# Will this change to a Trainium2 kernel pass its check?

The kernel runs 3 model parts in a row (pythia1b, helium, granmoe) on the 8 cores of one Trainium2 chip. It is written with Tile and Bass and kept as a source tree under src/, which a build step joins into one file. The check builds it, runs it in the instruction-level simulator with the race detector on, and compares the outputs with a reference. The source before the change passes.

## The change

~~~diff
--- a/src/granmoe/project.py
+++ b/src/granmoe/project.py
@@ -1,19 +1,24 @@
 from src.common.exchange import arrival
 from src.common.kit import ALU
 from src.common.norms import inverse_root
-from src.common.shapes import CORES, P
+from src.common.shapes import CORES, HALF, P
 from src.granmoe.config import PAIRS, PAST, SEQS, TILES, WIDTH
 def by_group(ap):
     return ap.rearrange("p g (r a) -> p r a g", a=2)
 def clear(k):
     k.pool.memset(k.a["g_x"], 0.0)
     k.cleared = k.settle("pool", k.pool.memset(k.a["g_mix"], 0.0))
+def keep_residual(k):
+    k.hold(k.pool, arrival(k, "y0"), arrival(k, "y1"))
+    for j in range(2):
+        k.kept = k.done("pool", k.pool.tensor_copy(k.a["y_last"][:, j], k.a[f"recv_y{j}"][:, 0:4, HALF - SEQS :]))
 def inputs(k, bank):
     k.bank(bank)
+    k.hold(k.pe, k.kept)
     out = k.a.f32(bank, P, TILES * SEQS)
     for j in range(2):
         lane = out.rearrange("p (i j t) -> p j i t", i=4, j=2)[:, j]
-        k.pe.matmul(lane, k.a["ident"], k.a[f"recv_y{j}"][:, 0:4, 168:192], start=j == 0, stop=False, skip_group_check=True)
+        k.pe.matmul(lane, k.a["ident"], k.a["y_last"][:, j], start=j == 0, stop=False, skip_group_check=True)
     k.hold(k.pe, arrival(k, "x"))
     for r in range(CORES):
         last = k.pe.matmul(out, k.a["ident"], k.a["recv_x"][:, r, :], start=False, stop=r == CORES - 1, skip_group_check=True)
--- a/src/helium/plan.py
+++ b/src/helium/plan.py
@@ -17,7 +17,8 @@
     ("send_x", "const", 5632, (P, 192), BF16, "hdown", "decode"),
     ("recv_h0", "act", 27648, (P, 8, HALF), BF16, "hdown", "decode"),
     ("recv_h1", "act", 30720, (P, 8, HALF), BF16, "hdown", "decode"),
-    ("recv_x", "w1", 22528, (P, 8, 192), BF16, "hdown", "decode"),
+    ("recv_x", "act", 6144, (P, 8, 192), BF16, "hdown", "decode"),
+    ("y_last", "const", 6016, (P, 2, 4, 24), BF16, "gate_up", "decode"),
     ("own_h", "act", 14336, (P, 2, HALF), BF16, "decode", "decode"),
     ("piece_h", "w1", 25600, (96, 2, OWN), BF16, "decode", "decode"),
     ("rows_h0", "w1", 0, (96, 2048), BF16, "hdown", "final"),
--- a/src/pythia1b/plan.py
+++ b/src/pythia1b/plan.py
@@ -26,8 +26,8 @@
     ("send_b", "act", 21504, (P, TILES, HALF), BF16, "down_b", "down_a"),
     ("recv_b0", "act", 27648, (P, 8, HALF), BF16, "front", "down_a"),
     ("recv_b1", "act", 30720, (P, 8, HALF), BF16, "front", "down_a"),
-    ("recv_y0", "act", 6144, (P, 8, HALF), BF16, "down_b", "decode"),
-    ("recv_y1", "act", 9216, (P, 8, HALF), BF16, "down_b", "decode"),
+    ("recv_y0", "act", 6144, (P, 8, HALF), BF16, "down_b", "gate_up"),
+    ("recv_y1", "act", 9216, (P, 8, HALF), BF16, "down_b", "gate_up"),
     ("send_early", "w1", 56832, (P, TILES, EARLY), BF16, "down_b", "hdown"),
     ("recv_early", "act", 16896, (P, 8, 2 * EARLY), BF16, "down_b", "hdown"),
     ("send_late", "w1", 26624, (P, TILES, LATE), BF16, "hdown", "decode"),
--- a/src/schedule.py
+++ b/src/schedule.py
@@ -60,19 +60,20 @@
     k.stream.feed(rest, arrival(k, "y1"), sent(k, "y1"), k.keys_read)
     second.down_early(k, range(0, 16, 2))
     second.send_early(k)
+    project.keep_residual(k)
     prepare.load_library(k)
     h_body.squares(k, 0)
     h_body.squares(k, 1)
 def layer_two(k):
     h_body.inputs(k)
+    exchange.signal(k, "read", k.kept, *k.squared, k.h_in_ready[1, 7])
     h_body.gate_and_up(k)
     exchange.signal(k, "gated", k.gate_up_done)
     prepare.clear_parts(k)
     h_body.down_first(k)
-    gated = arrival(k, "gated")
+    exchange.gather(k, "x", k.a["send_x"], k.a["recv_x"], k.shared, arrival(k, "read"))
     jobs = [row_transfer(k.a["piece_b"][:, n, :], k.a["rows_b"][:, n]) for n in range(2)]
-    exchange.to_root(k, [exchange.Job("rows_b", jobs, (*k.pieces_b, gated))])
-    exchange.gather(k, "x", k.a["send_x"], k.a["recv_x"], k.shared, gated)
+    exchange.to_root(k, [exchange.Job("rows_b", jobs, (*k.pieces_b, arrival(k, "gated")))])
     h_body.early_rows(k)
     take(h_body.down_lane(k, 0))
     h_body.send_lane(k, 0)
~~~

## Review

The change moves recv_x to the act region at 6144, over recv_y0, adds the tile y_last and a signal named read. src/common/exchange.py holds signal, gather, to_root and arrival. Which semaphores, queues and counts do these use, and who waits on them?

~~~text
$ cat -n src/common/exchange.py | sed -n '1,69p'
1	from typing import NamedTuple
2	from concourse.libnrt import PhysicalAddress
3	from concourse.replica_groups import get_dma_mask_from_physical, logical_to_physical_core_id
4	from src.common.order import Mark
5	from src.common.shapes import CORES, OWN
6	NODE_CORES, ALL_ENGINES = 128, 16
7	class Port:
8	    def __init__(self, k, name):
9	        self.arrived, self.sent = (k.tc.alloc_semaphore(f"{kind}_{name}") for kind in ("arrived", "sent"))
10	        self.total, self.own = 0, k.pool.remote_dma_broadcast_local_sem_inc
11	def _open(k, name, after):
12	    port = k.ports[name] = Port(k, name)
13	    k.hold(k.pool, *after)
14	    return port
15	def _send(k, name, out, in_, after, **pattern):
16	    port = _open(k, name, after)
17	    inst = k.pool.remote_dma_broadcast_einops(out, in_, port.arrived, port.sent, **pattern)
18	    port.total = inst.ins.remote_sem_inc()
19	class Job(NamedTuple):
20	    name: str
21	    transfers: list
22	    after: tuple
23	    from_root: bool = True
24	def to_root(k, jobs):
25	    ports = [Port(k, job.name) for job in jobs]
26	    for port, job in zip(ports, jobs):
27	        senders = range(0 if job.from_root else 1, CORES)
28	        port.total, port.own = sum(_engines(r) for r in senders) * len(job.transfers), ALL_ENGINES * len(job.transfers)
29	        k.ports[job.name] = port
30	    for arm in k.pool.switch_core_id(n=NODE_CORES):
31	        rank = arm.logical % CORES
32	        root = PhysicalAddress.from_phys(logical_to_physical_core_id(arm.logical - rank))
33	        mask = get_dma_mask_from_physical(arm.pa.phys, root.phys)
34	        assert mask.bit_count() == _engines(rank)
35	        for port, job in zip(ports, jobs):
36	            for mark in job.after:
37	                k.pool.wait_ge(mark.sem, mark.value)
38	            sent = 0
39	            if rank or job.from_root:
40	                for to, source in job.transfers:
41	                    k.pool.remote_dma(to(rank), source, port.arrived, port.sent, root.pnc, root.rid, mask)
42	                    sent += _engines(rank)
43	            if rank:
44	                k.pool.sem_inc(port.arrived, port.total)
45	            if sent < port.own:
46	                k.pool.sem_inc(port.sent, port.own - sent)
47	def all_sent(k):
48	    for name in k.ports:
49	        k.hold(k.pool, sent(k, name))
50	def _engines(rank):
51	    return ALL_ENGINES if rank < CORES // 2 else 8
52	def arrival(k, name):
53	    return Mark(k.ports[name].arrived, k.ports[name].total, None)
54	def sent(k, name):
55	    return Mark(k.ports[name].sent, k.ports[name].own, None)
56	def signal(k, name, *after):
57	    port = _open(k, name, after)
58	    inst = k.pool.remote_sem_update_broadcast(port.arrived, port.sent)
59	    port.total = inst.ins.remote_sem_inc()
60	def scatter(k, name, send, recv, *after):
61	    _send(k, name, recv, send, after, rearrange="R p S t -> S p R t")
62	def lane_of(ap, lane):
63	    return ap.rearrange("p (i j) t -> p j i t", j=2)[:, lane]
64	def both_lanes(ap):
65	    return ap.rearrange("p (i j) t -> p i (j t)", j=2)
66	def gather(k, name, mine, every, *after):
67	    _send(k, name, every, mine, after, repeat="R p f -> S p R f")
68	def row_transfer(piece, rows):
69	    return lambda rank: rows[:, rank * OWN : (rank + 1) * OWN], piece
~~~

src/common/order.py is likely the home of hold and done used by keep_residual. What do those calls wait for and on which engine?

~~~text
$ cat -n src/common/order.py | sed -n '1,71p'
1	from typing import NamedTuple
2	ENGINES = ("pe", "act", "dve", "pool", "sp")
3	class Mark(NamedTuple):
4	    sem: object
5	    value: int
6	    section: str | None
7	class Count:
8	    def __init__(self, k, name, step=1):
9	        self.k, self.sem, self.step, self.value = k, k.tc.alloc_semaphore(name), step, 0
10	    def mark(self, inst):
11	        inst.then_inc(self.sem, self.step)
12	        self.value += self.step
13	        return self.now()
14	    def now(self):
15	        return Mark(self.sem, self.value, self.k.section.name)
16	class Bank:
17	    def __init__(self, number):
18	        self.number, self.free = number, ()
19	class Section:
20	    def __init__(self, k, name, ends):
21	        self.k, self.name, self.ends, self.finished = k, name, ends, {}
22	    def finish(self, names, *marks):
23	        for name in names.split():
24	            self.finished[name] = marks
25	    def __enter__(self):
26	        k = self.k
27	        assert k.section is None
28	        k.section, k.seen = self, {}
29	        for count in k.all_counts():
30	            count.value = 0
31	        for bank in k.banks:
32	            bank.free = ()
33	        k.a.touched.clear()
34	        k.loaded.clear()
35	        self.done = {}
36	        k.tc.no_sync_barrier()
37	        self.critical = k.tc.tile_critical(name=self.name, done=self.done)
38	        self.critical.__enter__()
39	        return self
40	    def __exit__(self, kind, value, trace):
41	        k = self.k
42	        if kind is None:
43	            self.list_done()
44	        k.section = None
45	        stop = self.critical.__exit__(kind, value, trace)
46	        if kind is None:
47	            k.tc.no_sync_barrier()
48	        return stop
49	    def list_done(self):
50	        k = self.k
51	        ends = [k.counts[name].now() for name in self.ends if k.counts[name].value]
52	        lists = {(m.sem, m.value): [] for marks in self.finished.values() for m in marks}
53	        free = {f"bank{b.number}": b.free for b in k.banks}
54	        for name in sorted(k.a.touched):
55	            marks = self.finished.get(name) or free.get(name) or ends
56	            for mark in marks:
57	                assert mark.section == self.name, f"{name}: finished at a mark of section {mark.section}"
58	                lists.setdefault((mark.sem, mark.value), []).append(k.a.whole(name))
59	        for c in k.all_counts():
60	            if c.value:
61	                lists.setdefault((c.sem, c.value), [])
62	        self.done.update(lists)
63	def hold(k, engine, marks):
64	    for mark in marks:
65	        if mark is None:
66	            continue
67	        assert mark.section in (None, k.section.name), f"a mark of section {mark.section} is waited for in {k.section.name}"
68	        key = (id(engine), id(mark.sem))
69	        if k.seen.get(key, 0) < mark.value:
70	            engine.wait_ge(mark.sem, mark.value)
71	            k.seen[key] = mark.value
~~~

The lines show that signal holds pool, and that gather then writes remote recv_x. One hazard is a late recv_y0 reader missed by read. Which lines of src touch these names and marks?

~~~text
$ grep -rnE 'recv_y|recv_\{|"y0"|"y1"|recv_x|send_x|y_last|k\.squared|h_in_ready|k\.kept|k\.shared' src
src/schedule.py:60:    k.stream.feed(rest, arrival(k, "y1"), sent(k, "y1"), k.keys_read)
src/schedule.py:75:    exchange.gather(k, "x", k.a["send_x"], k.a["recv_x"], k.shared, gated)
src/pythia1b/plan.py:29:    ("recv_y0", "act", 6144, (P, 8, HALF), BF16, "down_b", "decode"),
src/pythia1b/plan.py:30:    ("recv_y1", "act", 9216, (P, 8, HALF), BF16, "down_b", "decode"),
src/pythia1b/second.py:33:    exchange.gather(k, f"y{lane}", k.a["own_b"][:, lane, :], k.a[f"recv_y{lane}"], folded, arrival(k, f"part_b{lane}"))
src/pythia1b/second.py:39:    exchange.scatter(k, "part_early", both_lanes(k.a["send_early"]), k.a["recv_early"], k.now("act"), arrival(k, "y1"))
src/granmoe/project.py:16:        k.pe.matmul(lane, k.a["ident"], k.a[f"recv_y{j}"][:, 0:4, 168:192], start=j == 0, stop=False, skip_group_check=True)
src/granmoe/project.py:19:        last = k.pe.matmul(out, k.a["ident"], k.a["recv_x"][:, r, :], start=False, stop=r == CORES - 1, skip_group_check=True)
src/helium/down.py:20:        k.shared = k.done(name, copy(k.a["send_x"][:, 24 * d : 24 * d + 24], out[:, FIRST:]))
src/helium/body.py:11:    k.h_in_ready = {}
src/helium/norm.py:10:        y, gain = k.a[f"recv_y{lane}"][:, i, :], k.a["gains"][:, GAIN_H + 2 * i + lane : GAIN_H + 2 * i + lane + 1]
src/helium/norm.py:11:        k.h_in_ready[lane, i] = k.done("dve", k.dve.tensor_scalar(k.a[f"h_in{lane}"][:, i, :], y, gain, None, ALU.mult))
src/helium/norm.py:14:    k.squared += (k.done("act", k.act.activation(k.a["h_sq"][:, lane], k.a[f"recv_y{lane}"], ACT.Square)),)
src/helium/norm.py:17:    k.hold(k.dve, *k.squared)
src/helium/plan.py:17:    ("send_x", "const", 5632, (P, 192), BF16, "hdown", "decode"),
src/helium/plan.py:20:    ("recv_x", "w1", 22528, (P, 8, 192), BF16, "hdown", "decode"),
src/helium/gate_up.py:16:    k.hold(k.pe, k.h_in_ready[lane, i], loaded)
~~~

The schedule places h_body.inputs before the new signal. A second hazard is a mark that does not cover all readers. What do inputs, squares and down_first wait for and issue?

~~~text
$ cat -n src/helium/body.py | sed -n '1,51p'
1	from src.common import exchange
2	from src.common.exchange import arrival, sent
3	from src.common.fold import to_rows
4	from src.common.shapes import EARLY
5	from src.helium import down, gate_up, norm
6	from src.pythia1b import finish
7	DOWN_BANKS = (0, 1, 2, 3)
8	def squares(k, lane):
9	    norm.squares(k, lane, sent(k, "part_b0"), sent(k, "part_b1"))
10	def inputs(k):
11	    k.h_in_ready = {}
12	    for lane in range(2):
13	        norm.scale_input(k, lane)
14	    norm.add_squares(k)
15	def gate_and_up(k):
16	    k.joined, k.gated = [None] * 7, [None] * 7
17	    k.act.preload_act_table_set("natural_log_exp_and_others")
18	    filled = gate_up.together(k, (0, 1, 2))
19	    norm.root(k, 1)
20	    k.act.preload_act_table_set("silu_and_others")
21	    gate_up.scale(k, 0, filled)
22	    gate_up.scale(k, 1, filled)
23	    for f in range(4):
24	        gate_up.join(k, f)
25	        if f == 0:
26	            halves = [(slice(96 * n, 96 * n + 96), k.a["piece_b"][:, n, :]) for n in range(2)]
27	            k.pieces_b = to_rows(k, k.a["own_b"], halves, 7, ("dve", "dve"), k.folded_b)
28	        gate_up.scale(k, f + 2, filled if f == 0 else gate_up.single(k, f + 2))
29	    gate_up.join(k, 4)
30	    gate_up.join(k, 5)
31	    gate_up.scale(k, 6, gate_up.single(k, 6))
32	    gate_up.join(k, 6)
33	    k.gate_up_done = k.now("pe")
34	def down_first(k):
35	    for d in range(3):
36	        down.product(k, d, DOWN_BANKS[d], range(6))
37	    opened = finish.residual(k, "early", 4)
38	    for d in range(8):
39	        bank = DOWN_BANKS[d % 4]
40	        down.keep_part(k, d, bank, down.product(k, d, bank, range(6, 7) if d < 3 else range(7)), "act")
41	    k.folded_early = finish.fold_early(k, 4, opened)
42	def down_lane(k, lane):
43	    for n, d in enumerate(range(8 + lane, 16, 2)):
44	        bank = DOWN_BANKS[n % 4]
45	        down.keep_part(k, d, bank, down.product(k, d, bank, range(7)), "dve" if n % 2 else "act")
46	        yield
47	def send_lane(k, lane):
48	    send = exchange.lane_of(k.a["send_h"], lane)
49	    exchange.scatter(k, f"part_h{lane}", send, k.a[f"recv_h{lane}"], k.now("act"), k.now("dve"), arrival(k, "gated"))
50	def early_rows(k):
51	    (k.piece_early,) = to_rows(k, k.a["own_early"], [(slice(0, EARLY), k.a["piece_early"])], 5, ("act",), k.folded_early)
~~~

Third hazard: bytes shared with another live tile. Which rows of the first plan lie at act 6144 and const 6016, and in which phases?

~~~text
$ cat -n src/pythia1b/plan.py | sed -n '1,60p'
1	from src.common.arena import BF16, F32
2	from src.common.shapes import EARLY, HALF, LATE, OWN, P, T, TILES
3	BUFFERS = [
4	    ("x", "w1", 0, (P, 3, 2048), BF16, "front", "front"),
5	    ("w_v", "w1", 12288, (P, 2, 2048), BF16, "front", "qk"),
6	    ("w_q", "w1", 20480, (P, 2, 2048), BF16, "front", "qk"),
7	    ("w_k", "w1", 28672, (P, 2, 2048), BF16, "front", "qk"),
8	    ("h_a", "w1", 36864, (P, TILES, T), BF16, "front", "qk"),
9	    ("h_m", "w1", 49280, (P, TILES, T), BF16, "front", "up"),
10	    ("w_up", "w2", 0, (P, 2, 8192), BF16, "front", "up"),
11	    ("w_o", "w3", 0, (P, 2, 2048), BF16, "front", "decode"),
12	    ("w_down", "w3", 8192, (P, 8, 2048), BF16, "front", "decode"),
13	    ("hid_b", "act", 0, (P, 8, HALF), BF16, "attend", "down_b"),
14	    ("hid_a", "act", 3072, (P, 8, HALF), BF16, "up", "decode"),
15	    ("q_t", "act", 6144, (P, 2, T), BF16, "qk", "attend"),
16	    ("k_t", "act", 7680, (P, 2, T), BF16, "qk", "attend"),
17	    ("trig_raw", "act", 9216, (48, 2, 8, 32), BF16, "front", "front"),
18	    ("junk", "act", 12288, (P, 2048), BF16, "front", "front"),
19	    ("v_r", "act", 13824, (P, 3, OWN), BF16, "qk", "attend"),
20	    ("probs", "act", 11520, (P, 3, T), BF16, "attend", "attend"),
21	    ("probs_t", "act", 9216, (P, 3, T), BF16, "attend", "attend"),
22	    ("mix_t", "act", 15360, (P, 2, T), BF16, "attend", "decode"),
23	    ("rope_tab", "act", 16896, (64, 2, T), BF16, "front", "attend"),
24	    ("rope_tmp", "act", 18432, (64, 2, T), F32, "attend", "attend"),
25	    ("x_own", "act", 66176, (P, 3, OWN), BF16, "front", "decode"),
26	    ("send_b", "act", 21504, (P, TILES, HALF), BF16, "down_b", "down_a"),
27	    ("recv_b0", "act", 27648, (P, 8, HALF), BF16, "front", "down_a"),
28	    ("recv_b1", "act", 30720, (P, 8, HALF), BF16, "front", "down_a"),
29	    ("recv_y0", "act", 6144, (P, 8, HALF), BF16, "down_b", "decode"),
30	    ("recv_y1", "act", 9216, (P, 8, HALF), BF16, "down_b", "decode"),
31	    ("send_early", "w1", 56832, (P, TILES, EARLY), BF16, "down_b", "hdown"),
32	    ("recv_early", "act", 16896, (P, 8, 2 * EARLY), BF16, "down_b", "hdown"),
33	    ("send_late", "w1", 26624, (P, TILES, LATE), BF16, "hdown", "decode"),
34	    ("recv_late", "w1", 42496, (P, 8, 2 * LATE), BF16, "hdown", "decode"),
35	    ("own_b", "const", 4096, (P, 2, HALF), BF16, "down_b", "decode"),
36	    ("own_early", "const", 4864, (P, 2, EARLY), BF16, "hdown", "decode"),
37	    ("fold_tmp", "act", 12288, (P, 2, 2 * EARLY), F32, "down_b", "decode"),
38	    ("piece_b", "act", 67712, (96, 2, OWN), BF16, "gate_up", "hdown"),
39	    ("piece_early", "w1", 37376, (P, OWN), BF16, "hdown", "decode"),
40	    ("piece_late", "w1", 37888, (LATE, OWN), BF16, "decode", "decode"),
41	    ("rows_b", "w1", 14336, (96, 2, 2048), BF16, "hdown", "final"),
42	    ("rows_early", "w1", 28672, (P, 2048), BF16, "hdown", "final"),
43	    ("rows_late", "w1", 32768, (LATE, 2048), BF16, "hdown", "final"),
44	    ("gains", "const", 0, (P, 88), F32, "front", "final"),
45	    ("rows_ln", "const", 4096, (8, 1024), BF16, "front", "front"),
46	    ("rows_rms", "const", 6144, (12, OWN), BF16, "front", "front"),
47	    ("rows_qk", "const", 352, (2, OWN), BF16, "front", "front"),
48	    ("rows_up", "act", 18432, (1, 1024), BF16, "front", "front"),
49	    ("rows_out", "act", 68736, (3, OWN), BF16, "front", "decode"),
50	    ("pick_biases", "act", 69248, (3, P), BF16, "front", "decode"),
51	    ("bias", "const", 928, (P, 20), F32, "front", "final"),
52	    ("stats", "const", 1024, (P, 2, 4, 6), F32, "front", "front"),
53	    ("moments", "const", 1312, (P, 2, 2), F32, "front", "front"),
54	    ("norm_scale", "const", 1344, (P, 3), F32, "front", "front"),
55	    ("act_sums", "const", 1376, (P, 4), F32, "front", "front"),
56	    ("row_max", "const", 1408, (P, 3, 2), F32, "front", "down_a"),
57	    ("row_sum", "const", 1440, (P, 3, 2), F32, "front", "down_a"),
58	]
59	GAIN_A, BIAS_A, GAIN_M, BIAS_M, GAIN_H, GAIN_G = 0, 16, 32, 48, 64, 80
60	B_Q, B_K, B_V, B_O, B_DOWN, B_UP, B_OUT = 0, 2, 4, 6, 8, 10, 18
~~~

The diff gives src/helium/plan.py rows for recv_x and y_last. Which other rows of that plan share act 6144 or const 6016, and in which phases?

~~~text
$ cat -n src/helium/plan.py | sed -n '1,25p'
1	from src.common.arena import BF16, F32
2	from src.common.shapes import HALF, OWN, P, TILES
3	from src.helium.config import HIDDEN
4	BUFFERS = [
5	    ("w_gate", "w1", 0, (P, 8, 2 * HIDDEN), BF16, "attend", "gate_up"),
6	    ("h_up_lo", "w1", 28160, (P, 6, 2 * HIDDEN), BF16, "attend", "gate_up"),
7	    ("h_up_hi", "w1", 49280, (P, 2, 2 * HIDDEN), BF16, "down_b", "gate_up"),
8	    ("h_down", "w2", 0, (P, 7, 2048), BF16, "down_b", "hdown"),
9	    ("h_sq", "act", 21504, (P, 2, 8, HALF), BF16, "gate_up", "gate_up"),
10	    ("h_in0", "act", 27648, (P, 8, HALF), BF16, "gate_up", "gate_up"),
11	    ("h_in1", "act", 30720, (P, 8, HALF), BF16, "gate_up", "gate_up"),
12	    ("h_hid", "act", 0, (P, 7, HALF), BF16, "gate_up", "hdown"),
13	    ("h_root", "act", 14336, (P, HALF), F32, "gate_up", "gate_up"),
14	    ("h_tmp0", "act", 33792, (P, 2, HALF), F32, "gate_up", "gate_up"),
15	    ("h_tmp1", "act", 35328, (P, 2, HALF), F32, "gate_up", "gate_up"),
16	    ("send_h", "act", 21504, (P, TILES, HALF), BF16, "hdown", "decode"),
17	    ("send_x", "const", 5632, (P, 192), BF16, "hdown", "decode"),
18	    ("recv_h0", "act", 27648, (P, 8, HALF), BF16, "hdown", "decode"),
19	    ("recv_h1", "act", 30720, (P, 8, HALF), BF16, "hdown", "decode"),
20	    ("recv_x", "w1", 22528, (P, 8, 192), BF16, "hdown", "decode"),
21	    ("own_h", "act", 14336, (P, 2, HALF), BF16, "decode", "decode"),
22	    ("piece_h", "w1", 25600, (96, 2, OWN), BF16, "decode", "decode"),
23	    ("rows_h0", "w1", 0, (96, 2048), BF16, "hdown", "final"),
24	    ("rows_h1", "w1", 4096, (96, 2048), BF16, "hdown", "final"),
25	]
~~~

The plan rows put recv_x at act 6144 in hdown, right on recv_y0 until gate_up, and y_last at const 6016 over rows_rms of the front phase. What do done and settle in src/common/kit.py signal, and when?

~~~text
$ cat -n src/common/kit.py | sed -n '1,39p'
1	from itertools import islice
2	from concourse import mybir
3	from src.common.order import ENGINES, Bank, Count, Section, hold
4	from src.common.stream import Stream
5	ALU = mybir.AluOpType
6	ACT = mybir.ActivationFunctionType
7	class Kit:
8	    def __init__(self, tc, arena, ins, outs):
9	        self.tc, self.nc, self.a, self.ins, self.outs = tc, tc.nc, arena, ins, outs
10	        self.pe, self.act, self.dve = tc.nc.tensor, tc.nc.scalar, tc.nc.vector
11	        self.pool, self.sp = tc.nc.gpsimd, tc.nc.sync
12	        self.counts = {name: Count(self, "count_" + name) for name in ENGINES}
13	        self.banks = [Bank(b) for b in range(8)]
14	        self.section, self.seen = None, {}
15	        self.stream = Stream(self)
16	        self.small = {name: Count(self, "small_" + name, step=16) for name in ("gains", "trig", "biases", "rest")}
17	        self.loaded, self.ports, self.squared = {}, {}, ()
18	    def all_counts(self):
19	        return [*self.counts.values(), *self.stream.slots, *self.small.values()]
20	    def open(self, name, ends=("pe", "act", "dve")):
21	        return Section(self, name, ends)
22	    def hold(self, engine, *marks):
23	        hold(self, engine, marks)
24	    def done(self, engine, inst):
25	        return self.counts[engine].mark(inst)
26	    def settle(self, engine, inst):
27	        mark = self.done(engine, inst)
28	        self.hold(getattr(self, engine), mark)
29	        return mark
30	    def now(self, engine):
31	        return self.counts[engine].now()
32	    def bank(self, number):
33	        self.hold(self.pe, *self.banks[number].free)
34	        self.banks[number].free = ()
35	    def release(self, number, *marks):
36	        self.banks[number].free += marks
37	def take(steps, n=99):
38	    for _ in islice(steps, n):
39	        pass
~~~

The search shows that norm.py reads recv_y0 and recv_y1 at lines 10 and 14 and sets k.squared. Which arrivals do these reads wait for, and does h_in_ready[1, 7] come last on its engine?

~~~text
$ cat -n src/helium/norm.py | sed -n '1,29p'
1	from src.common.exchange import arrival
2	from src.common.kit import ACT, ALU
3	from src.common.norms import inverse_root
4	from src.common.shapes import CORES, HALF, P
5	from src.helium.config import WIDTH
6	from src.pythia1b.plan import GAIN_H
7	def scale_input(k, lane):
8	    k.hold(k.dve, arrival(k, f"y{lane}"))
9	    for i in range(CORES):
10	        y, gain = k.a[f"recv_y{lane}"][:, i, :], k.a["gains"][:, GAIN_H + 2 * i + lane : GAIN_H + 2 * i + lane + 1]
11	        k.h_in_ready[lane, i] = k.done("dve", k.dve.tensor_scalar(k.a[f"h_in{lane}"][:, i, :], y, gain, None, ALU.mult))
12	def squares(k, lane, *free):
13	    k.hold(k.act, arrival(k, f"y{lane}"), *free)
14	    k.squared += (k.done("act", k.act.activation(k.a["h_sq"][:, lane], k.a[f"recv_y{lane}"], ACT.Square)),)
15	def add_squares(k):
16	    sq = k.a["h_sq"]
17	    k.hold(k.dve, *k.squared)
18	    k.settle("dve", k.dve.tensor_tensor(sq[:, 0], sq[:, 0], sq[:, 1], ALU.add))
19	    k.settle("dve", k.dve.tensor_tensor(sq[:, 0, 0:4], sq[:, 0, 0:4], sq[:, 0, 4:8], ALU.add))
20	    k.square_sums = k.done("dve", k.dve.tensor_tensor(sq[:, 0, 0:2], sq[:, 0, 0:2], sq[:, 0, 2:4], ALU.add))
21	def root(k, bank):
22	    k.bank(bank)
23	    k.hold(k.pe, k.square_sums)
24	    out = k.a.f32(bank, P, HALF)
25	    for r in range(2):
26	        last = k.pe.matmul(out, k.a["ones"], k.a["h_sq"][:, 0, r, :], start=r == 0, stop=r == 1)
27	    k.hold(k.act, k.done("pe", last))
28	    k.root_ready = inverse_root(k, k.a["h_root"], out, WIDTH, k.a["eps"])
29	    k.release(bank, k.root_ready)
~~~

The norm.py lines order h_in_ready[1, 7] last among the dve reads and k.squared holds both act reads; order.py counts cover earlier increments. The search shows k.shared set at down.py line 20 from send_x writes. Fourth hazard: pool now waits for it before rows_b. Which d and which engine set it, and how are down products ordered?

~~~text
$ cat -n src/helium/down.py | sed -n '1,23p'
1	from src.common.shapes import HALF, P
2	from src.helium.config import HID_TILES, tile_rows
3	FIRST = 168
4	def product(k, d, bank, hidden):
5	    i, j = divmod(d, 2)
6	    if hidden[0] == 0:
7	        k.bank(bank)
8	    out = k.a.f32(bank, P, HALF)
9	    for f in hidden:
10	        k.hold(k.pe, k.loaded[f"h_down{f}"], k.joined[f])
11	        rows = tile_rows(f)
12	        cols = k.a["h_down"][:rows, f, :].rearrange("p (i q j) -> p i j q", i=8, j=2)[:, i, j, :]
13	        last = k.pe.matmul(out, cols, k.a["h_hid"][:rows, f, :], start=f == 0, stop=f == HID_TILES - 1)
14	    return k.done("pe", last)
15	def keep_part(k, d, bank, filled, name):
16	    engine, copy = (k.dve, k.dve.tensor_copy) if name == "dve" else (k.act, k.act.copy)
17	    out = k.a.f32(bank, P, HALF)
18	    k.hold(engine, filled)
19	    if d < 8:
20	        k.shared = k.done(name, copy(k.a["send_x"][:, 24 * d : 24 * d + 24], out[:, FIRST:]))
21	    kept = k.done(name, copy(k.a["send_h"][:, d, :], out))
22	    k.release(bank, kept)
23	    return kept
~~~

The plans show rows_rms at const 6144 as a neighbour of y_last; a further table may lie in src/common. Which rows use the const zone, and which lines touch rows_rms?

~~~text
$ grep -rnE '"const"|rows_rms|SEQS =|SEQS,|HALF,? ?.*=|PADDED.*=|BUFFERS' src
src/main.py:20:    plans = (consts.BUFFERS, p_plan.BUFFERS, h_plan.BUFFERS, g_plan.BUFFERS)
src/common/arena.py:7:ZONES = {"const": (0, 6656), "w1": (6656, 61568), "w2": (68224, 32768), "w3": (100992, 40960), "act": (141952, 70400)}
src/common/consts.py:8:BUFFERS = [
src/common/consts.py:9:    ("ident", "const", 1856, (P, P), BF16, "front", "final"),
src/common/consts.py:10:    ("ones", "const", 2112, (P, P), BF16, "front", "final"),
src/common/consts.py:11:    ("causal", "const", 2368, (P, P), BF16, "front", "final"),
src/common/consts.py:12:    ("turn", "const", 2624, (64, 64), BF16, "front", "final"),
src/common/consts.py:13:    ("eps", "const", 2752, (P, 1), F32, "front", "final"),
src/common/consts.py:14:    ("eps_ln", "const", 2784, (P, 1), F32, "front", "final"),
src/common/vectors.py:8:    "rows_rms": (("helium_g_m", 0), ("granmoe_g_a", 8)),
src/common/vectors.py:53:    _transposed(k, "rows_rms", 12, 2, rms)
src/common/shapes.py:5:HALF = 192
src/common/store.py:11:    _rows(k, k.outs[0][HALF:, :].rearrange("(n p) d -> p n d", p=96), k.a["rows_b"])
src/common/store.py:22:        k.act.dma_start(out=k.outs[2][:, 256 * i : 256 * i + 256], in_=k.a["g_out"][PADDED * i : PADDED * i + SEQS, :])
src/pythia1b/plan.py:3:BUFFERS = [
src/pythia1b/plan.py:35:    ("own_b", "const", 4096, (P, 2, HALF), BF16, "down_b", "decode"),
src/pythia1b/plan.py:36:    ("own_early", "const", 4864, (P, 2, EARLY), BF16, "hdown", "decode"),
src/pythia1b/plan.py:44:    ("gains", "const", 0, (P, 88), F32, "front", "final"),
src/pythia1b/plan.py:45:    ("rows_ln", "const", 4096, (8, 1024), BF16, "front", "front"),
src/pythia1b/plan.py:46:    ("rows_rms", "const", 6144, (12, OWN), BF16, "front", "front"),
src/pythia1b/plan.py:47:    ("rows_qk", "const", 352, (2, OWN), BF16, "front", "front"),
src/pythia1b/plan.py:51:    ("bias", "const", 928, (P, 20), F32, "front", "final"),
src/pythia1b/plan.py:52:    ("stats", "const", 1024, (P, 2, 4, 6), F32, "front", "front"),
src/pythia1b/plan.py:53:    ("moments", "const", 1312, (P, 2, 2), F32, "front", "front"),
src/pythia1b/plan.py:54:    ("norm_scale", "const", 1344, (P, 3), F32, "front", "front"),
src/pythia1b/plan.py:55:    ("act_sums", "const", 1376, (P, 4), F32, "front", "front"),
src/pythia1b/plan.py:56:    ("row_max", "const", 1408, (P, 3, 2), F32, "front", "down_a"),
src/pythia1b/plan.py:57:    ("row_sum", "const", 1440, (P, 3, 2), F32, "front", "down_a"),
src/granmoe/config.py:1:SEQS = 24
src/granmoe/config.py:14:PADDED = 32
src/granmoe/project.py:5:from src.granmoe.config import PAIRS, PAST, SEQS, TILES, WIDTH
src/granmoe/plan.py:3:from src.granmoe.config import COLUMNS, HEAD, LANES, NEW, PADDED, PAIRS, ROWS, SEQS, TILES
src/granmoe/plan.py:5:BUFFERS = [
src/granmoe/plan.py:6:    ("k_past", "act", 36864, (ROWS, SEQS, LANES * HEAD), BF16, "front", "down_b"),
src/granmoe/plan.py:7:    ("v_stage", "act", 36864, (ROWS, SEQS, LANES * HEAD), BF16, "down_a", "decode"),
src/granmoe/plan.py:19:    ("g_trig", "const", 3264, (P, 2, 32), BF16, "front", "final"),
src/granmoe/plan.py:20:    ("row_trig", "const", 1472, (1, 2, 32), BF16, "front", "front"),
src/granmoe/plan.py:21:    ("parity", "const", 2816, (P, PAIRS, 2, 2), F32, "front", "final"),
src/granmoe/plan.py:22:    ("pick_new", "const", 3008, (NEW + 1, P), BF16, "front", "final"),
src/granmoe/plan.py:23:    ("g_x", "const", 3392, (P, TILES, PADDED), BF16, "up", "decode"),
(46 lines in all)
~~~

The const search names rows_rms at vectors.py lines 8 and 53, whose bytes 6144 to 6656 meet y_last at 6016 plus 384. Which engines write and read rows_rms, and before which marks?

~~~text
$ cat -n src/common/vectors.py | sed -n '1,75p'
1	from concourse import bass
2	from src.common.kit import ALU
3	from src.common.shapes import OWN, P, T
4	from src.pythia1b.plan import B_DOWN, B_K, B_O, B_OUT, B_Q, B_UP, B_V
5	GAINS = {"rows_ln": (("g_a", 0), ("b_a", 2), ("g_m", 4), ("b_m", 6))}
6	OTHERS = {
7	    "rows_up": (("b_up", 0),), "rows_out": (("b_v", 0), ("b_o", 1), ("b_down", 2)), "rows_qk": (("b_q", 0), ("b_k", 1)),
8	    "rows_rms": (("helium_g_m", 0), ("granmoe_g_a", 8)),
9	}
10	def _rows(k, groups):
11	    for to, rows in groups.items():
12	        tile = k.a[to]
13	        for name, first in rows:
14	            v = k.ins[name if "helium" in name or "granmoe" in name else "pythia1b_" + name].rearrange("(r c) -> r c", c=tile.shape[1])
15	            yield tile[first : first + v.shape[0], :], v
16	def load_gains(k):
17	    for out, in_ in _rows(k, GAINS):
18	        k.small["gains"].mark(k.act.dma_start(out=out, in_=in_))
19	def load_small(k):
20	    for n, name in enumerate(("cos", "sin")):
21	        v = k.ins["pythia1b_" + name].rearrange("(p j) e -> p j e", j=8)
22	        k.small["trig"].mark(k.sp.dma_start(out=k.a["trig_raw"][:, n], in_=v))
23	    for out, in_ in _rows(k, OTHERS):
24	        k.small["biases"].mark(k.sp.dma_start(out=out, in_=in_))
25	    for n, name in enumerate(("cos", "sin")):
26	        k.small["biases"].mark(k.sp.dma_start(out=k.a["row_trig"][:, n, :], in_=k.ins["granmoe_" + name][:, :]))
27	def load_own(k):
28	    rank = k.sp.partition_id()
29	    k.is_root = rank < 1
30	    own = k.ins["pythia1b_x"][:, bass.ds(rank * OWN, OWN)].rearrange("(n p) d -> p n d", p=P)
31	    k.small["rest"].mark(k.sp.dma_start(out=k.a["x_own"], in_=own))
32	def _transposed(k, name, rows, lanes, out):
33	    source = k.a[name].rearrange("r (q j) -> r j q", j=lanes)
34	    for j in range(lanes):
35	        last = k.pe.transpose(out[:, j, :rows], source[:, j, :], k.a["ident"][:rows, :rows])
36	    return last
37	def transpose_gains(k):
38	    k.bank(3)
39	    k.hold(k.pe, k.small["gains"].now())
40	    ln = k.a.bf16(3, P, 64).rearrange("p (j r) -> p j r", j=8)
41	    k.hold(k.act, k.done("pe", _transposed(k, "rows_ln", 8, 8, ln)))
42	    k.gains_made = k.done("act", k.act.copy(k.a["gains"][:, :64].rearrange("p (r j) -> p j r", j=8), ln))
43	    k.release(3, k.gains_made)
44	def transpose_others(k, banks, pause):
45	    for bank in banks:
46	        k.bank(bank)
47	    k.hold(k.pe, k.small["trig"].now(), k.small["biases"].now())
48	    flat, bias = k.a.bf16(banks[0], P, 2 * T + 56)[:, 2 * T :], k.a["bias"]
49	    up, out = flat[:, :16].rearrange("p (j r) -> p j r", j=8), flat[:, 16:24].rearrange("p (j r) -> p j r", j=2)
50	    qk, rms = flat[:, 24:28].rearrange("p (t r) -> p t r", t=2), flat[:, 28:52].rearrange("p (j r) -> p j r", j=2)
51	    _transposed(k, "rows_up", 1, 8, up)
52	    _transposed(k, "rows_out", 3, 2, out)
53	    _transposed(k, "rows_rms", 12, 2, rms)
54	    for t in range(2):
55	        k.pe.transpose(qk[:, t, :], k.a["rows_qk"][:, P * t : P * (t + 1)], k.a["ident"][:2, :2])
56	    for which, bank in enumerate(banks):
57	        pause()
58	        table = k.a.f32(bank, 64, T).rearrange("p (t j) -> p j t", j=8)
59	        for j in range(8):
60	            for half in range(2):
61	                rows = k.a["trig_raw"][:, which, j, :]
62	                last = k.pe.matmul(table[32 * half : 32 * half + 32, j, :], rows, k.a["ident"][:48, :48], start=True, stop=True)
63	    here = k.a.f32(banks[1], P, T + 64)[:, T:].rearrange("p (w e) -> p w e", w=2)
64	    last = k.pe.matmul(here, k.a["ones"][:1, :], k.a["row_trig"], start=True, stop=True)
65	    k.hold(k.act, k.done("pe", last))
66	    k.act.copy(k.a["g_trig"], here)
67	    k.act.copy(bias[:, B_Q : B_K + 2].rearrange("p (r t) -> p t r", t=2), qk)
68	    k.act.copy(bias[:, B_V : B_DOWN + 2].rearrange("p (r j) -> p j r", j=2), out[:, :, :3])
69	    k.act.copy(bias[:, B_UP : B_UP + 8], up[:, :, 0])
70	    k.biases_made = k.done("act", k.act.copy(k.a["gains"][:, 64:].rearrange("p (r j) -> p j r", j=2), rms))
71	    for which, bank in enumerate(banks):
72	        k.tables_made = k.done("act", k.act.copy(k.a["rope_tab"][:, which, :], k.a.f32(bank, 64, T)))
73	        k.release(bank, k.tables_made)
74	    k.hold(k.pool, k.biases_made)
75	    k.done("pool", k.pool.tensor_tensor(bias[:, B_OUT:], bias[:, B_O:B_DOWN], bias[:, B_DOWN : B_DOWN + 2], ALU.add))
~~~

The vectors.py lines put rows_rms transposes before biases_made, which pool itself waits for at line 74, so y_last is ordered after them. In down_first the mark k.shared is on act, behind finish.residual on PE. Which marks does src/pythia1b/finish.py wait for there, and does it build any receive tile name?

~~~text
$ cat -n src/pythia1b/finish.py | sed -n '1,54p'
1	from src.common.exchange import arrival
2	from src.common.fold import sum_parts
3	from src.common.kit import ALU, take
4	from src.common.shapes import CORES, EARLY, HALF, LATE, P
5	from src.pythia1b.plan import B_OUT
6	ROWS_OF = {
7	    "b": ((1, slice(64, 128), 0), (2, slice(0, 128), 64)),
8	    "early": ((0, slice(0, 128), 0),),
9	}
10	WIDTH = {"b": HALF, "early": EARLY}
11	def residual(k, part, bank):
12	    k.bank(bank)
13	    k.hold(k.pe, k.small["rest"].now())
14	    out, steps = k.a.f32(bank, P, 2, WIDTH[part]), [(j, *row) for j in range(2) for row in ROWS_OF[part]]
15	    for step in steps:
16	        j, n, rows, at = step
17	        x = k.a["x_own"][rows, n, :].rearrange("p (q j) -> p j q", j=2)[:, j, :]
18	        tokens, last = out[:, j, at : at + rows.stop - rows.start], step == steps[-1]
19	        inst = k.pe.matmul(tokens, x, k.a["ident"][rows, rows], start=step == steps[0], stop=last, skip_group_check=True)
20	    return k.done("pe", inst)
21	def _add(k, part, lane, bank, parts, opened):
22	    bias, own = k.a["bias"][:, B_OUT + lane : B_OUT + lane + 1], k.a["own_" + part][:, lane, :]
23	    k.hold(k.dve, opened)
24	    mark = k.done("dve", k.dve.scalar_tensor_tensor(own, k.a.f32(bank, P, 2, WIDTH[part])[:, lane, :], bias, parts, ALU.add, ALU.add))
25	    if lane == 1:
26	        k.release(bank, mark)
27	    return mark
28	def fold_b(k, lane, bank, opened):
29	    k.hold(k.dve, arrival(k, f"part_b{lane}"))
30	    take(sum_parts(k, k.a[f"recv_b{lane}"]))
31	    return _add(k, "b", lane, bank, k.a["fold_tmp"][:, 0, :HALF], opened)
32	def fold_early(k, bank, opened):
33	    k.hold(k.dve, arrival(k, "part_early"))
34	    take(sum_parts(k, k.a["recv_early"]))
35	    return [_add(k, "early", j, bank, k.a["fold_tmp"][:, 0, j * EARLY : (j + 1) * EARLY], opened) for j in range(2)][-1]
36	def open_late(k, banks):
37	    for j, bank in enumerate(banks):
38	        k.bank(bank)
39	        out, lane = k.a.f32(bank, LATE, P), lambda rows: rows.rearrange("p (q j) -> p j q", j=2)[:, j, :]
40	        k.pe.matmul(out, k.a["ident"][:LATE, :LATE], lane(k.a["x_own"][:LATE, 1, :]), start=True, stop=False, skip_group_check=True)
41	        k.pe.matmul(out, k.a["pick_biases"][:, :LATE], lane(k.a["rows_out"]), start=False, stop=False, skip_group_check=True)
42	def rows_late(k, banks):
43	    k.hold(k.pe, arrival(k, "part_late"))
44	    marks = []
45	    for j, (bank, engine) in enumerate(zip(banks, ("act", "dve"))):
46	        for r in range(CORES):
47	            parts = k.a["recv_late"][:, r, j * LATE : (j + 1) * LATE]
48	            last = k.pe.matmul(k.a.f32(bank, LATE, P), parts, k.a["ident"], start=False, stop=r == CORES - 1, skip_group_check=True)
49	        on, copy = (k.dve, k.dve.tensor_copy) if engine == "dve" else (k.act, k.act.copy)
50	        k.hold(on, k.done("pe", last))
51	        piece = k.a["piece_late"].rearrange("p (q j) -> p j q", j=2)[:, j, :]
52	        marks.append(k.done(engine, copy(piece, k.a.f32(bank, LATE, P))))
53	        k.release(bank, marks[-1])
54	    return marks
~~~

The readers, places and waits read so far are consistent; remote-ring limits were not read. Does the check agree that the kernel passes?

## Verdict

1. The change puts recv_x on recv_y0's bytes at act 6144, copies the late y columns to y_last, adds the signal read, and gathers x before rows_b.
2. Overwrite of recv_y0: the old plan kept it until decode, and gated guarded w1. The readers now are norm.py 10 and 14 and keep_residual. Signal read holds pool for k.kept, both k.squared marks and h_in_ready[1, 7], the last dve read. The gather holds arrival read. Closed.
3. y_last: pool holds both y arrivals; PE holds k.kept, whose count covers both copies. Its bytes 6016 to 6400 start where send_x ends (5632 + 384). They meet rows_rms, but PE's transposes precede biases_made, for which pool waits at vectors.py 74. Closed.
4. rows_b still waits for pieces_b and gated inside each arm; send_lane holds gated again. Closed.
5. Deadlock: pool waits for k.shared on act. The PE products need h_down, joined and banks; finish.residual needs small rest. None of these lines waits for rows_b. The read marks precede the signal without a later pool action. Closed.
6. Counts: each Port allocates its own two semaphores, so read shares none with gated; all_sent waits for its local side. Closed.
7. Open: limits of remote descriptor rings were not read; one more signal of gated's kind likely fits. The heaviest risk, the recv_y0 overwrite, is ordered.

Forecast: passes.

## The check

~~~text
tile_stack_pythia1b_helium_granmoe.py: 42 modules, 1616 lines
Relative error of output 0 in the simulator: 4.123e-03
Relative error of output 1 in the simulator: 4.884e-03
Relative error of output 2 in the simulator: 4.895e-03
1 passed
~~~

## What the pass rests on

The check agreed that the changed kernel passes, with relative errors of 4.123e-03, 4.884e-03 and 4.895e-03, though it shows no reason. The x gather writes recv_x over recv_y0 on each core. Does removing just its wait for read arrivals leave those writes unordered with reads on other cores?

The wait of pool for arrival read in the gather of x is what lets a core write recv_x, at act 6144, into the other cores' memory only after each has read recv_y0 in norm.py lines 10 and 14 and in keep_residual. The remaining wait, k.shared, is a mark of the sender's own act engine, and gated is waited for after the gather. Without the read arrivals, the remote write and those reads on the receiver should be unordered, so the kernel should fail with a data race.

~~~diff
--- a/src/schedule.py
+++ b/src/schedule.py
@@ -71,7 +71,7 @@
     exchange.signal(k, "gated", k.gate_up_done)
     prepare.clear_parts(k)
     h_body.down_first(k)
-    exchange.gather(k, "x", k.a["send_x"], k.a["recv_x"], k.shared, arrival(k, "read"))
+    exchange.gather(k, "x", k.a["send_x"], k.a["recv_x"], k.shared)
     jobs = [row_transfer(k.a["piece_b"][:, n, :], k.a["rows_b"][:, n]) for n in range(2)]
     exchange.to_root(k, [exchange.Job("rows_b", jobs, (*k.pieces_b, arrival(k, "gated")))])
     h_body.early_rows(k)
~~~

The build likely succeeds, and the race detector likely raises RaceCondition in the simulator between the remote write of recv_x and a read of recv_y0 on another core, either in norm.py or in keep_residual.

~~~text
tile_stack_pythia1b_helium_granmoe.py: 42 modules, 1616 lines
E   concourse.bass_interp.WorkerRaceCondition: Worker process crashed during simulation: 1 (exit code 1), 2 (exit code 1), 3 (exit code 1), 4 (exit code 1), 5 (exit code 1), 6 (exit code 1), 7 (exit code 1)
E   Worker 1 raised bass_rust.RaceCondition: Multi-core race on timed_kernel/recv_x_2252: prior op issued by core 0, current op issued by core 5 (detected on core 0)
E   WRITE(timed_kernel/recv_x_2252) without proper synchronization with prior op READ(timed_kernel/recv_y0_1525) which is core 0 DVE instruction #90, but this WRITE is only synchronized with core 0 DVE instructions through #84.
E   Prior Instruction I-1781 : DVE TensorScalarPtr out=[dt.bfloat16@timed_kernel/h_in0_1775_set+960:[[1536, 128], [1, 192]]] in=[dt.bfloat16@timed_kernel/recv_y0_1525_set+960:[[1536, 128], [1, 192]], dt.float32@timed_kernel/gains_343_set+74:[[88, 128], [1, 1]]] op0=AluOpType.mult reverse0=False op1=AluOpType.bypass reverse1=False apply_transpose=False is_tensor_scalar_addr=False is_scalar_tensor_tensor=False is_tensor_tensor_scan=False negate_second_output=False  update:S[count_dve]++1 layer=timed_kernel
E   Current Instruction I-2254 :  PL RemoteDMABroadcastHostgenTriggerAnt wait:S[count_act]>=105 out=[dt.bfloat16@timed_kernel/recv_x_2252_set:[[1536, 128], [1, 1536]]] in=[dt.bfloat16@timed_kernel/send_x_2172_set:[[192, 128], [1, 192]]] contiguous_bytes=384 remote_sem=132 remote_sem_name=arrived_x local_sem_update=SyncUpdate(sync_type='semaphore', id=133, ant_name='sent_x', update_mode='sem-add-imm', update_value=16, update_reg=None) src_stride_d=0 src_stride_i=262144 src_stride_j=0 dst_stride_s=384 dst_stride_i=262144 dst_stride_j=0 dim_i=128 dim_j=1 dst_shared=False cce=0 cce_dtype=0 replica_group_size=8 port_peer_only=False  layer=timed_kernel
E   Prior READ AP: PhysicalAccessPattern(ap=[[1536, 128], [1, 192]], offset=960, dtype=dt.bfloat16, dynamic_ap_info=None, memref='timed_kernel/recv_y0_1525', memsetref='timed_kernel/recv_y0_1525_set', shape_register=None, bass_ap=None)
E   Current WRITE AP: PhysicalAccessPattern(ap=[[1536, 128], [1, 192]], offset=960, dtype=dt.bfloat16, dynamic_ap_info=None, memref='timed_kernel/recv_x_2252', memsetref='timed_kernel/recv_x_2252_set', shape_register=None, bass_ap=None)
E   Shadow view of prior READ:1254
E   Shadow view of current WRITE:1254
E   Prior Instruction Traceback:
E     File "test_sim_stack_pythia1b_helium_granmoe.py", line 1161, in test_tile_stack_pythia1b_helium_granmoe
E       _rtest()
E     File "test_sim_stack_pythia1b_helium_granmoe.py", line 867, in test_tile_stack_pythia1b_helium_granmoe
E       _ret = tile_stack_pythia1b_helium_granmoe_kernel(tc, ins, outs)
E     File "src/main.py:23, in tile_stack_pythia1b_helium_granmoe_kernel
E       schedule__run(k)
E     File "src/schedule.py:18, in schedule__run
E       schedule__layer_two(k)
E     File "src/schedule.py:68, in schedule__layer_two
E       helium_body__inputs(k)
E     File "src/helium/body.py:13, in helium_body__inputs
E       helium_norm__scale_input(k, lane)
E     File "src/helium/norm.py:11, in helium_norm__scale_input
E       k.h_in_ready[lane, i] = k.done("dve", k.dve.tensor_scalar(k.a[f"h_in{lane}"][:, i, :], y, gain, None, common_kit__ALU.mult))
E   Current Instruction Traceback:
E     File "test_sim_stack_pythia1b_helium_granmoe.py", line 1161, in test_tile_stack_pythia1b_helium_granmoe
E       _rtest()
E     File "test_sim_stack_pythia1b_helium_granmoe.py", line 867, in test_tile_stack_pythia1b_helium_granmoe
E       _ret = tile_stack_pythia1b_helium_granmoe_kernel(tc, ins, outs)
E     File "src/main.py:23, in tile_stack_pythia1b_helium_granmoe_kernel
E       schedule__run(k)
E     File "src/schedule.py:18, in schedule__run
E       schedule__layer_two(k)
E     File "src/schedule.py:74, in schedule__layer_two
E       common_exchange__gather(k, "x", k.a["send_x"], k.a["recv_x"], k.shared)
E     File "src/common/exchange.py:67, in common_exchange__gather
E       common_exchange___send(k, name, every, mine, after, repeat="R p f -> S p R f")
E     File "src/common/exchange.py:17, in common_exchange___send
E       inst = k.pool.remote_dma_broadcast_einops(out, in_, port.arrived, port.sent, **pattern)
E     File "concourse/bass.py", line 830, in remote_dma_broadcast_einops
E   (The other workers' errors are in this exception's `raised`, and on stderr.)
1 failed
~~~

## Why

In src/schedule.py, pool sends the signal read after holding k.kept, both k.squared marks and h_in_ready[1, 7], whose dve count covers the earlier dve reads of recv_y0 in src/helium/norm.py. Pool later waits for arrival read before the gather of x writes recv_x, which now occupies recv_y0's bytes at act 6144. With that wait removed, the run raised RaceCondition: core 5's write of recv_x was unordered with core 0's DVE read of recv_y0. The runs do not isolate k.kept, the k.squared marks, PE's wait before reading y_last, or the later place of rows_b.

Before the change (with gated) and in the version that passed (with read), the gather of x waited for the arrival of a signal that pool sent after waiting for earlier local work; with the arrival of read no longer awaited, the remote write raced.

Read before the verdict: src/common/exchange.py:1-69, src/common/order.py:1-71, src/helium/body.py:1-51, src/pythia1b/plan.py:1-60, src/helium/plan.py:1-25, src/common/kit.py:1-39, src/helium/norm.py:1-29, src/helium/down.py:1-23, src/common/vectors.py:1-75, src/pythia1b/finish.py:1-54.
